# Will this change to a Trainium2 kernel pass its check?

The kernel runs 4 model parts in a row (aimv2, gmlpb, mamba370, rnnt) on the 8 cores of one Trainium2 chip. It is written with Tile and Bass and kept as a source tree under src/, which a build step joins into one file. The check builds it, runs it in the instruction-level simulator with the race detector on, and compares the outputs with a reference. The source before the change passes.

## The change

~~~diff
--- a/src/aimv2/dense.py
+++ b/src/aimv2/dense.py
@@ -8,7 +8,7 @@
 from src.gmlpb.loads import constants
 from src.gmlpb.position import Turn, pad
 from src.mamba370 import weights
-ISSUE = {1: "down01", 2: "win1", 4: "win2", 5: "win0"}
+ISSUE = {1: "down01", 2: "wout0"}
 def dense(k):
     nc = k.nc
     with section(k, "aimv2_dense"):
@@ -20,7 +20,7 @@
         own.last_root()
         c = own.sums(1)
         k.pe.hold(nc.sync, c)
-        k.stream.issue("wpg")
+        k.stream.issue("win2")
         ready = [own.last_turn(k.bank[6])]
         own.root()
         turn.tiles(k.bank[4:6], 0)
@@ -29,7 +29,6 @@
         gate_up.ahead(k, 0, (k.bank[0], k.bank[1]))
         ready += own.turn((k.bank[7], k.bank[6]))
         gate_up.ahead(k, 1, (k.bank[2], k.bank[3]))
-        k.stream.take(nc.vector)
         nc.scalar.preload_act_table_set(SILU)
         for _ in range(2):
             copied = turn.copy(nc.scalar, k.act)
@@ -41,8 +40,6 @@
                 k.stream.issue(ISSUE[g])
             if g == 1:
                 weights.halves(k)
-            if 2 <= g <= 4:
-                weights.fold(k, g - 2)
         ready = gate_up.gate_up(k, ready, behind)
         nc.scalar.preload_act_table_set(LN_EXP)
         k.act(nc.scalar.activation(k["hf"][:], k["hdt"][:, 1, :], ACT.Exp))
@@ -52,6 +49,7 @@
         counts = [first_sums(k, 0, bank, cols=cols, late=(gate_up.GROUPS[-1][0], ready[-1])) for bank, cols in pieces]
         sums = gate_up.later(k, 0, (k.bank[1], k.bank[2]))
         ready = dense_in.norm_in(k, [(lambda i=i, p=p: first_out(k, 0, *p, counts[i]), p[1]) for i, p in enumerate(pieces)], k.bank[4])
+        k.stream.issue("wpg")
         nc.scalar.preload_act_table_set(GELU)
         left = gate_up.later_out(k, 0, (k.bank[1], k.bank[2]), sums)
         k.io[0].hold(nc.tensor, rows)
--- a/src/common/outputs.py
+++ b/src/common/outputs.py
@@ -27,12 +27,10 @@
         return gather(k, ("y1_all", 768, 512, _tokens(k["y1"], ABC)))
 def store_early(k, y1):
     mark = k.nc.dram_tensor("mark", [1, 16], BF16)
-    behind = k.nc.sync.dma_start(out=mark[:, :], in_=k["recv5_1"][0:1, 0, 0, 0:16])
-    with k.tc.issue_after(behind.ins):
+    with k.tc.issue_after(k.nc.sync.dma_start(out=mark[:, :], in_=k["recv5_1"][0:1, 0, 0, 0:16]).ins):
         store(k, k.outs[1], y1[:])
-    return behind
-def late(k, behind):
-    with k.tc.issue_after(behind.ins):
+def late(k, after):
+    with k.tc.issue_after(after.ins):
         y0, = gather(k, ("y0_all", 768, 1024, _tokens(k["y0_0"], ABC)))
     store(k, k.outs[0][0:768, :], y0[:])
     y2, = gather(k, ("y2_all", 512, 1024, _tokens(k["y2"], AB)))
--- a/src/common/vectors.py
+++ b/src/common/vectors.py
@@ -11,6 +11,7 @@
     "ucols": (CONST + 1152, [128, 14], F32),
     "bsrep": (CONST + 768, [97, 192], BF16),
     "skip": (CONST + 4288, [128, 2], BF16),
+    "skipf": (CONST + 1216, [128, 2], F32),
     "hdt": (CONST + 4320, [128, 2, 4], BF16),
     "hf": (CONST + 4352, [128, 4], F32),
     "h0": (CONST + 1664, [SEQ, 512], BF16),
--- a/src/gmlpb/dense_out.py
+++ b/src/gmlpb/dense_out.py
@@ -3,6 +3,7 @@
 from src.common.pe import Feed, warm
 from src.common.section import behind, finished, section
 from src.mamba370.own import norm_in, turned
+from src.mamba370.weights import fold
 def dense_out(k):
     nc, pe, dve = k.nc, k.pe, k.dve
     with section(k, "gmlpb_out"):
@@ -21,7 +22,7 @@
                     dve.hold(nc.tensor, dve(nc.vector.tensor_tensor(prod[half, tiles], k["recv3_1"][half].rearrange("p (j i) t -> p i j t", i=2)[:, i], u[half, tiles], ALU.mult)))
             if g == 0:
                 dve.hold(nc.sync)
-                k.stream.issue("rback0")
+                k.stream.issue("down10")
             for t in range(4 * g, 4 * g + 4):
                 mm = nc.tensor.matmul(k.bank[5][0:ABC, :], prod[:, t, :], k[f"wout{t // 6}"][:, t % 6, :], start=False, stop=t == 11)
         c = pe(mm)
@@ -39,6 +40,7 @@
         first = first_sums(k, 1, k.bank[7], 0, 8)
         rest.drain()
         summed = pe.n
+        fold(k, 2)
         pe.hold(nc.vector, first)
         first_part(k, k.bank[7])
         release(k, 0)
--- a/src/gmlpb/spatial.py
+++ b/src/gmlpb/spatial.py
@@ -2,7 +2,7 @@
 from src.common.dims import ALU
 from src.common.section import behind, finished, section
 from src.gmlpb.config import parts
-from src.mamba370.weights import tap_diagonals
+from src.mamba370.weights import fold, tap_diagonals
 def spatial(k):
     nc, pe = k.nc, k.pe
     with section(k, "gmlpb_spatial"):
@@ -17,6 +17,7 @@
                     if not started:
                         started = True
                         pe.hold(nc.sync, pe(mm))
+                        k.stream.take(nc.vector)
                         k.stream.issue("wout1")
                 pe.hold(nc.vector, pe(mm))
                 out, off = (t.rearrange("p (c t) -> p c t", c=4) for t in (ps[:, 0:384], k["goff"][:, q, 384 * th:384 * th + 384]))
@@ -26,8 +27,10 @@
         for b in range(4):
             finished(k, f"bank{b}", (pe, pe.n), copied[b])
         behind(k)
-        k.dve.hold(nc.vector)
+        k.dve.hold(nc.scalar)
         tap_diagonals(k)
+        for part in range(2):
+            fold(k, part)
         sums = gate_up.later(k, 2, (k.bank[5], k.bank[6]))
         gate_up.later_out(k, 2, (k.bank[5], k.bank[6]), sums)
 
--- a/src/mamba370/sequence.py
+++ b/src/mamba370/sequence.py
@@ -1,6 +1,5 @@
-from src.aimv2.down import first_out, first_pieces
 from src.common.lanes import Steps
-from src.common.pe import Feed, warm
+from src.common.pe import warm
 from src.common.section import behind, finished, section
 from src.mamba370 import link, steps
 from src.mamba370.mix import Mix
@@ -73,27 +72,21 @@
         link.values(k, s, bank[7])
         mix.near(2)
         mix.product(0)
-        s.need(nc.tensor, "behind")
-        tail = Feed(first_pieces(k, 1, bank[0], 8))
-        tail.take(2)
         mix.cut(3)
         mix.join(1)
         mix.far(2)
         mix.product(1)
-        tail.take(2)
         p.silu("z1")
         p.tanh("z0")
         mix.near(3)
         mix.join(2)
         mix.far(3)
         mix.product(2)
-        tail.take(3)
         p.silu("z0")
         mix.finish(0)
         part.square(0)
         for t in range(4):
             part.product(t, 0)
-        tail.take(3)
         mix.join(3)
         mix.product(3)
         mix.finish(1)
@@ -116,8 +109,6 @@
             finished(k, f"send5_{i}", *[s.at[f"O{t}"] for t in tiles], *([s.at["Q"]] if i == 1 else []))
         k.stream.release("mwo", *s.at["Y7"])
         behind(k)
-        tail.drain()
-        first_out(k, 1, bank[0])
         s.need(nc.tensor, "O3")
         warm(k, k.bank[7], 1)
 
--- a/src/mamba370/weights.py
+++ b/src/mamba370/weights.py
@@ -1,9 +1,10 @@
-from src.common.dims import ALU
+from src.common.dims import ACT, ALU
 from src.common.vectors import column
 def halves(k):
     taps = column(k, "taps", 16)
     k.dve.hold(k.nc.vector)
     k.dve(k.nc.vector.tensor_scalar(taps, taps, 0.5, None, ALU.mult))
+    k.dve(k.nc.vector.tensor_copy(k["skipf"][:], k["skip"][:]))
     k.dve(k.nc.vector.tensor_scalar(k["ghalf"][:], column(k, "mamba370_g_a", 8)[:, 4:8], 0.5, None, ALU.mult))
 def fold(k, part):
     nc, dve, wf, cols = k.nc, k.dve, k["wf"], column(k, "mamba370_g_a", 8)
@@ -18,10 +19,10 @@
         last = nc.vector.scalar_tensor_tensor(wf[:, kt, lo:lo + n], src[:, kt + 4, 0:n], g[:, kt:kt + 1], wf[:, kt, lo:lo + n], ALU.mult, ALU.add)
     k.stream.release(name, dve, dve(last), last=part > 0)
 def tap_diagonals(k):
-    nc = k.nc
+    act, ident = k.nc.scalar.activation, k["ident"][:]
     for j in range(16):
-        last = nc.vector.tensor_scalar(k["dtap"][:, j, :], k["ident"][:], column(k, "taps", 16)[:, j:j + 1], None, ALU.mult)
+        last = act(k["dtap"][:, j, :], ident, ACT.Copy, scale=column(k, "taps", 16)[:, j:j + 1])
     for f in range(2):
-        last = nc.vector.tensor_scalar(k["dskip"][:, f, :], k["ident"][:], k["skip"][:, f:f + 1], None, ALU.mult)
-    k.dve(last)
+        last = act(k["dskip"][:, f, :], ident, ACT.Copy, scale=k["skipf"][:, f:f + 1])
+    k.act(last)
 
--- a/src/rnnt/last.py
+++ b/src/rnnt/last.py
@@ -1,4 +1,4 @@
-from src.aimv2.down import release, rest_out, rest_sums
+from src.aimv2.down import first_out, first_pieces, release, rest_out, rest_sums
 from src.common.dims import LN_EXP, SIGMOID
 from src.common.pe import Feed, warm
 from src.common.section import behind, finished, section
@@ -21,7 +21,8 @@
         ready = own.add(k, scale, k.bank[2], summed, "y2T0")
         driven = drive.drive(k, ready)
         k.pool.hold(nc.vector, padded)
-        at, rest = {}, Feed(rest_sums(k, k.bank[0], 8, 22))
+        at, left = {}, Feed(first_pieces(k, 1, k.bank[0], 8))
+        rest = Feed(rest_sums(k, k.bank[3], 8, 22))
         def between(i):
             if i in LOADS:
                 k.pe.hold(nc.sync)
@@ -30,22 +31,26 @@
                 at["rows"] = own.rows(k, at.get("second", ready), k.bank[2], f"y2T{i // 4}")
             if i in (1, 2):
                 at["sums"] = own.add_up(k, i + 1, k.bank[3])
-            if i:
+            left.take(4)
+            if i == 3:
+                at["left"] = k.pe.n
+            if i > 2:
                 rest.take(1)
-            if i == 7:
-                at["rest"] = k.pe.n
-                release(k, 1, 2)
             if i == 8:
                 mlp.early(k, k.dve.n)
             if i == 9:
-                warm(k, k.bank[3], 2)
+                at["rest"] = k.pe.n
+                release(k, 1, 2)
+                warm(k, k.bank[2], 2)
         def after(i):
             if i in (0, 4):
                 own.rows_out(k, at["rows"], k.bank[2], i // 4)
-            if i == 7:
-                rest_out(k, k.bank[0], at["rest"], "y0_1")
             if i == 2:
                 at["second"] = own.add(k, scale, k.bank[3], at["sums"], "y2T1")
+            if i == 3:
+                first_out(k, 1, k.bank[0], count=at["left"])
+            if i == 9:
+                rest_out(k, k.bank[3], at["rest"], "y0_1")
         end = loop.loop(k, driven, first_n, between, after)
         nc.scalar.preload_act_table_set(LN_EXP)
         end = mlp.mlp(k, end)
--- a/src/rnnt/mlp.py
+++ b/src/rnnt/mlp.py
@@ -19,7 +19,7 @@
     nc, pe, act, dve = k.nc, k.pe, k.act, k.dve
     x, wide = _input(k), lambda t: t.unsqueeze(1).to_broadcast([128, 4, 64])
     bo = column(k, "rnnt_b_o", 4).unsqueeze(2).to_broadcast([128, 4, 64])
-    warm(k, k.bank[3], 1)
+    warm(k, k.bank[2], 1)
     pe.hold(nc.vector, c)
     c = dve(nc.vector.tensor_tensor(k["rxb"][:], x, bo, ALU.add))
     dve(nc.vector.tensor_tensor(k["x3"][:], x, bo, ALU.add))
@@ -27,7 +27,7 @@
     for j in range(4):
         last = nc.tensor.matmul(k.bank[1][:, 0:64], k["ones"][:], k["rxb"][:, j, :], start=j == 0, stop=j == 3)
     c = pe(last)
-    warm(k, k.bank[3], 3)
+    warm(k, k.bank[2], 3)
     pe.hold(nc.vector, c)
     dve.hold(nc.vector)
     c = dve(nc.vector.scalar_tensor_tensor(k["xc"][:], wide(k.bank[1][:, 0:64]), -1 / DIM, k["x3"][:], ALU.mult, ALU.add))
@@ -46,7 +46,7 @@
     for part in ("rxb", "xlo"):
         for j in range(4):
             _rows(k, j // 2, slice(128 * (j % 2), 128 * (j % 2) + 128), k[part][:, j, :], k["ident"][:], part == "rxb" and j % 2 == 0)
-    warm(k, k.bank[3], 2)
+    warm(k, k.bank[2], 2)
     dve.hold(nc.vector, gained)
     g, b = k["xg"], column(k, "rnnt_b_m", 4)
     dve(nc.vector.tensor_tensor(g[:], g[:], wide(k["xrs"][:]), ALU.mult))
--- a/src/schedule.py
+++ b/src/schedule.py
@@ -10,19 +10,19 @@
 from src.mamba370.sequence import sequence
 from src.rnnt.last import last
 from src.rnnt import loads as rnnt_loads
-LOADS = [*gmlpb_loads.POSITION, *aimv2_loads.FIRST[:11], mamba_loads.W_IN[0], *aimv2_loads.FIRST[11:], *mamba_loads.W_IN[1:],
-         *aimv2_loads.DOWN[0], *gmlpb_loads.W_IN, *gmlpb_loads.W_OUT, aimv2_loads.DOWN[1][0], *mamba_loads.W_OUT, rnnt_loads.GATES[2],
-         *aimv2_loads.DOWN[1][1:], rnnt_loads.GATES[3], *rnnt_loads.GATES[:2], *rnnt_loads.DENSE]
-SLOT = [*range(13),
-        0, 13, 1,
-        2, 3,
-        4, 5, 6,
-        7, 0, 2,
-        14, 8,
-        9, 13, 2,
-        10, 11, 12,
-        7, 14,
-        1, 8, 0, 3, 4]
+LOADS = [*gmlpb_loads.POSITION, *aimv2_loads.FIRST, *gmlpb_loads.W_IN[:2], *aimv2_loads.DOWN[0], gmlpb_loads.W_IN[2], gmlpb_loads.W_OUT[0],
+         *mamba_loads.W_IN, gmlpb_loads.W_OUT[1], aimv2_loads.DOWN[1][0], *mamba_loads.W_OUT, *rnnt_loads.GATES[2:], *rnnt_loads.GATES[:2],
+         *aimv2_loads.DOWN[1][1:], *rnnt_loads.DENSE]
+SLOT = [*range(14), 1,
+        0, 2,
+        4, 5, 6, 7,
+        14,
+        8, 9, 3,
+        10, 11,
+        0,
+        2, 7, 8, 14,
+        12, 13,
+        1, 9, 10, 4, 11]
 def run(k):
     attention(k)
     turn = "R e S t -> S e R t"
@@ -36,9 +36,12 @@
     arrived = k.nc.gpsimd.tensor_copy(k["ghalf"][0:1, 0:1], k["recv4"][0:1, 0, 0, 0:1])
     early = outputs.gather_early(k, arrived)
     sequence(k)
-    for h in range(2):
-        exchange.send(k, *[(k[f"recv5_{i}"][:], k[f"send5_{i}"][:], "R p S q l -> S p R q l") for i in range(2 * h, 2 * h + 2)])
-    behind = outputs.store_early(k, *early)
+    part = lambda i: (k[f"recv5_{i}"][:], k[f"send5_{i}"][:], "R p S q l -> S p R q l")
+    exchange.send(k, part(0), part(1))
+    arrived = k.nc.gpsimd.tensor_copy(k["ghalf"][0:1, 1:2], k["recv5_1"][0:1, 0, 0, 0:1])
+    with k.tc.issue_after(arrived.ins):
+        exchange.send(k, part(2), part(3))
+    outputs.store_early(k, *early)
     last(k)
-    outputs.late(k, behind)
+    outputs.late(k, arrived)
 
~~~

## Review

The change moves the order of weight loads and their slots, the calls of fold from src/mamba370/weights.py, the tap and skip diagonals and the second half of the down product. Which files does src/ hold?

~~~text
$ wc -l src/*
     1 src/NAME
    78 src/aimv2/attend.py
   108 src/aimv2/attention.py
     8 src/aimv2/config.py
    81 src/aimv2/dense.py
    43 src/aimv2/down.py
    69 src/aimv2/gate_up.py
    31 src/aimv2/loads.py
    44 src/aimv2/norm.py
    49 src/aimv2/plan.py
    61 src/aimv2/project.py
    43 src/aimv2/qkv.py
    40 src/aimv2/scores.py
   206 src/build.py
    19 src/common/arena.py
    40 src/common/consts.py
    10 src/common/dims.py
    22 src/common/exchange.py
    36 src/common/kit.py
    42 src/common/lanes.py
    15 src/common/norms.py
    43 src/common/outputs.py
    40 src/common/pe.py
    31 src/common/section.py
    44 src/common/stream.py
    52 src/common/vectors.py
     7 src/gmlpb/config.py
    68 src/gmlpb/dense_in.py
    50 src/gmlpb/dense_out.py
    30 src/gmlpb/loads.py
    29 src/gmlpb/offset.py
    27 src/gmlpb/plan.py
    30 src/gmlpb/position.py
    32 src/gmlpb/spatial.py
    28 src/main.py
     4 src/mamba370/config.py
    33 src/mamba370/link.py
    12 src/mamba370/loads.py
    52 src/mamba370/mix.py
    46 src/mamba370/own.py
    34 src/mamba370/partial.py
    53 src/mamba370/plan.py
    48 src/mamba370/project.py
   122 src/mamba370/sequence.py
    55 src/mamba370/steps.py
    26 src/mamba370/weights.py
     3 src/rnnt/config.py
    26 src/rnnt/drive.py
    53 src/rnnt/last.py
    14 src/rnnt/loads.py
    61 src/rnnt/loop.py
    98 src/rnnt/mlp.py
    21 src/rnnt/plan.py
    43 src/schedule.py
  2361 total
~~~

The listing shows the files of src/, among them src/common/stream.py with 44 lines. How does the weight stream in src/common/stream.py issue, take and release the slots?

~~~text
$ cat -n src/common/stream.py | sed -n '1,44p'
1	from src.common.arena import RING, SLOT, SLOTS
2	from src.common.lanes import Lane
3	from src.common.section import finished
4	class Stream:
5	    def __init__(self, k, loads, slots):
6	        self.k, self.loads, self.next = k, loads, 0
7	        self.lane = [Lane(k.tc, f"slot{s}") for s in range(SLOTS + 1)]
8	        self.slot = {load[0]: s for load, s in zip(loads, slots, strict=True)}
9	        self.holder, self.freed = {}, set()
10	        self.credit, self.arrival = {}, {}
11	        k.lanes += self.lane
12	        k.loose |= set(self.lane)
13	    def restart(self):
14	        self.credit, self.arrival = {}, {}
15	    def take(self, engine):
16	        name, shape, _ = self.loads[self.next]
17	        s = self.slot[name]
18	        old = self.holder.get(s)
19	        assert old is None or old in self.freed, f"{name} would overwrite {old}, which is still in use"
20	        for lane, count in self.credit.pop(s, ()):
21	            lane.hold(engine, count)
22	        self.holder[s] = name
23	        self.next += 1
24	        return self.k.place(name, RING + SLOT * s, shape)
25	    def issue(self, upto):
26	        k = self.k
27	        while upto not in self.holder.values() or self.holder[self.slot[upto]] != upto:
28	            name, _, parts = self.loads[self.next]
29	            t, lane = self.take(k.nc.sync), self.lane[self.slot[name]]
30	            for where, src in parts(k):
31	                lane.dma(k.nc.sync.dma_start(out=t[where], in_=src))
32	            self.arrival[name] = lane.n
33	            finished(k, name, (lane, lane.n))
34	    def ready(self, engine, *names):
35	        for name in names:
36	            if name in self.arrival:
37	                self.lane[self.slot[name]].hold(engine, self.arrival[name])
38	    def release(self, name, lane, count, last=True):
39	        s = self.slot[name]
40	        arrived = [(self.lane[s], self.arrival[name])] if name in self.arrival else []
41	        finished(self.k, name, *arrived, (lane, count))
42	        if last:
43	            self.credit[s] = ((lane, count),)
44	            self.freed.add(name)
~~~

The new SBUF tile skipf sits at CONST + 1216. Which tiles in src/common/vectors.py share these bytes?

~~~text
$ cat -n src/common/vectors.py | sed -n '1,52p'
1	import concourse.bass as bass
2	from src.common.arena import CONST
3	from src.common.dims import BF16, F32, SEQ
4	from src.common.pe import flip, flip_out
5	FIRST = {"gmlpb_g_a0": 0, "gmlpb_b_a0": 4, "mamba370_g_a": 8, "mamba370_g_o": 16, "taps": 18, "rnnt_g_m": 34, "rnnt_b_m": 38, "rnnt_b_mup": 42, "rnnt_b_in": 58, "rnnt_b_o": 70}
6	ROWS = 74
7	PLAN = {
8	    "rows": (CONST + 3488, [ROWS, 128], BF16),
9	    "cols": (CONST + 1280, [128, ROWS], F32),
10	    "urows": (CONST + 4032, [14, 128], BF16),
11	    "ucols": (CONST + 1152, [128, 14], F32),
12	    "bsrep": (CONST + 768, [97, 192], BF16),
13	    "skip": (CONST + 4288, [128, 2], BF16),
14	    "hdt": (CONST + 4320, [128, 2, 4], BF16),
15	    "hf": (CONST + 4352, [128, 4], F32),
16	    "h0": (CONST + 1664, [SEQ, 512], BF16),
17	    "ghalf": (CONST + 4640, [128, 4], F32),
18	}
19	def column(k, name, n):
20	    return k["cols"][:, FIRST[name]:FIRST[name] + n]
21	def load(k, lane, pid):
22	    nc, ins, rows = k.nc, k.ins, k["rows"]
23	    start = nc.gpsimd.dma_start
24	    for name, lo in FIRST.items():
25	        if name != "taps":
26	            src = ins[name].rearrange("(k p) -> k p", p=128)
27	            lane.dma(start(out=rows[lo:lo + src.shape[0], :], in_=src))
28	    taps, lo = ins["mamba370_taps"], FIRST["taps"]
29	    for f in range(2):
30	        lane.dma(start(out=rows[lo + 4 * f:lo + 4 * f + 4, :], in_=taps[:, bass.ds(pid * 256 + 128 * f, 128)]))
31	        lane.dma(start(out=rows[lo + 8 + 4 * f:lo + 12 + 4 * f, :], in_=taps[:, 2048 + 128 * f:2176 + 128 * f]))
32	    b_in = ins["gmlpb_b_in0"][0:1536]
33	    lane.dma(start(out=k["urows"][0:8, :], in_=b_in.rearrange("(c f) -> c f", f=192)[:, 0:128]))
34	    lane.dma(start(out=k["urows"][8:12, :].rearrange("j (h f) -> j h f", h=2), in_=b_in.rearrange("(j h f) -> j h f", h=2, f=192)[:, :, 128:192]))
35	    g, b = (ins[f"gmlpb_{n}_s0"][bass.ds(pid * 192, 192)] for n in "gb")
36	    lane.dma(start(out=k["urows"][12:13, :], in_=g[0:128].unsqueeze(0)))
37	    for i in range(2):
38	        lane.dma(start(out=k["urows"][13:14, 64 * i:64 * i + 64], in_=g[128:192].unsqueeze(0)))
39	    lane.dma(start(out=k["bsrep"][0:96, :], in_=b.partition_broadcast(96)))
40	    lane.dma(start(out=k["prow"][96:97, :], in_=ins["gmlpb_b_pos0"].rearrange("t o -> o t")))
41	    for h in range(4):
42	        out = k["skip"][64 * (h % 2):64 * (h % 2) + 64, h // 2:h // 2 + 1]
43	        lane.dma(start(out=out, in_=ins["mamba370_skip"][h:h + 1].partition_broadcast(64), allow_slow_non_contiguous=True))
44	    for i, n in enumerate(("dt_bias", "a_log")):
45	        lane.dma(start(out=k["hdt"][:, i, :], in_=ins[f"mamba370_{n}"].partition_broadcast(128)))
46	    lane.dma(start(out=k["h0"][:], in_=ins["rnnt_h0"]))
47	    return lane.n
48	def turn(k, banks):
49	    view, c = flip(k, banks[0], k["rows"], ROWS, 1)
50	    flip_out(k, k["cols"][:].unsqueeze(1), view, c)
51	    view, c = flip(k, banks[1], k["urows"], 14, 1)
52	    flip_out(k, k["ucols"][:].unsqueeze(1), view, c)
~~~

The plan for the mamba370 tiles has 53 lines. Where do dtap, dskip and the send5 and recv5 tiles lie?

~~~text
$ cat -n src/mamba370/plan.py | sed -n '1,53p'
1	from src.common.arena import CONST, EXTRA, RECV
2	from src.common.arena import WORK as W
3	from src.common.dims import AB, BF16, CORES, F32
4	from src.mamba370.config import DIM, T
5	PLAN = {
6	    "dtap": (W + 41856, [128, 16, 128], BF16),
7	    "dskip": (W + 45952, [128, 2, 128], BF16),
8	    "hn": (W + 16896, [AB, 512], BF16),
9	    "mjunk": (W + 17920, [AB, 512], BF16),
10	    "send4": (W + 18944, [128, 4, AB], BF16),
11	    "mstats": (W + 64896, [128, 8], F32),
12	    "recv4": (RECV + 8704, [128, CORES, 4, AB], BF16),
13	    "mhT": (W + 20448, [128, 4, T], BF16),
14	    "pre": (W + 24544, [128, 4, 516], BF16),
15	    "u": (W + 28672, [128, 4, T], BF16),
16	    "zs": (W + 9728, [128, 2, T], BF16),
17	    **{n: (CONST + 2688 + 64 * i, [128, 4, 4], F32) for i, n in enumerate(("xb", "ab", "da", "runp"))},
18	    "parts": (CONST + 3744, [128, 4, 12], BF16),
19	    "runt": (CONST + 3840, [128, 4, 4], F32),
20	    "run3": (W + 47872, [12, T], BF16),
21	    "runc": (W + 51968, [128, 4, 4], F32),
22	    "dtc": (W + 52032, [128, 4, 4], F32),
23	    "vd": (W + 52096, [128, 4, 4, 64], BF16),
24	    "gt": (W + 54144, [128, 1280], BF16),
25	    "fd0": (W + 56704, [128, 1280], BF16),
26	    "fd1": (W + 16896, [128, 1280], BF16),
27	    "lt0": (W + 59264, [128, 1280], BF16),
28	    "lt1": (W + 61824, [128, 1280], BF16),
29	    "dg0": (W + 6144, [128, 4, 128], F32),
30	    "dg1": (W + 49920, [128, 4, 128], F32),
31	    "th0": (W, [128, T], BF16),
32	    "th1": (W + 1024, [128, T], BF16),
33	    "th2": (W + 2048, [128, T], BF16),
34	    "th3": (W + 3072, [128, T], BF16),
35	    "gated0": (EXTRA + 6144, [128, CORES, AB], BF16),
36	    "gated1": (EXTRA + 7168, [128, CORES, AB], BF16),
37	    "msq0": (W + 30720, [128, CORES, AB], BF16),
38	    "msq1": (W + 31744, [128, CORES, AB], BF16),
39	    "send5_0": (W + 24576, [128, CORES, 2, AB], BF16),
40	    "send5_1": (W + 26624, [128, CORES, 3, AB], BF16),
41	    "send5_2": (W, [128, CORES, 2, AB], BF16),
42	    "send5_3": (W + 2048, [128, CORES, 2, AB], BF16),
43	    "recv5_0": (RECV, [128, CORES, 2, AB], BF16),
44	    "recv5_1": (RECV + 2048, [128, CORES, 3, AB], BF16),
45	    "recv5_2": (RECV + 5120, [128, CORES, 2, AB], BF16),
46	    "recv5_3": (RECV + 12800, [128, CORES, 2, AB], BF16),
47	    "y2": (W + 22528, [AB, DIM], BF16),
48	    "y1T": (W + 19712, [128, 4, AB], BF16),
49	    "mrs": (W + 6144, [128, AB], F32),
50	    "mpart": (W + 6400, [128, 4, AB], F32),
51	    "y2T0": (W + 7424, [128, 4, AB], BF16),
52	    "y2T1": (W + 8192, [128, 4, AB], BF16),
53	}
~~~

The plan in src/common/vectors.py gives skipf 1216 to 1224 within CONST, beside ucols at 1152 plus 14 times 4, ending at 1208, and cols from 1280; bsrep ends at 768 plus 384, or 1152, so skipf shares no byte with these. What waits do the lanes in src/common/lanes.py put in?

~~~text
$ cat -n src/common/lanes.py | sed -n '1,42p'
1	class Lane:
2	    def __init__(self, tc, name):
3	        self.sem, self.n, self.seen = tc.alloc_semaphore(name), 0, {}
4	    def restart(self):
5	        self.n, self.seen = 0, {}
6	    def __call__(self, inst, by=1):
7	        inst.then_inc(self.sem, by)
8	        self.n += by
9	        return self.n
10	    def dma(self, inst):
11	        return self(inst, 16)
12	    def hold(self, engine, count=None):
13	        count = self.n if count is None else count
14	        if count > self.seen.get(engine.engine, 0):
15	            engine.wait_ge(self.sem, count)
16	            self.seen[engine.engine] = count
17	class Ring:
18	    def __init__(self, items):
19	        self.items, self.turn = list(items), -1
20	        self.credit = [None] * len(self.items)
21	    def take(self, *engines):
22	        self.turn += 1
23	        credit = self.credit[self.turn % len(self.items)]
24	        for lane, count in credit or ():
25	            for engine in engines:
26	                lane.hold(engine, count)
27	        return self.items[self.turn % len(self.items)]
28	    def give(self, *credit):
29	        self.credit[self.turn % len(self.items)] = credit
30	class Steps:
31	    def __init__(self, k):
32	        self.k, self.at, self.reader = k, {}, {}
33	    def need(self, engine, *names):
34	        for name in names:
35	            lane, count = self.at[name]
36	            lane.hold(engine, count)
37	    def mark(self, name, lane, inst):
38	        self.at[name] = (lane, lane(inst))
39	    def take(self, engine, buffer, reader):
40	        if buffer in self.reader:
41	            self.need(engine, self.reader[buffer])
42	        self.reader[buffer] = reader
~~~

The new code calls first_pieces, first_out, rest_sums, rest_out and release in other places. How are they written, and which bank, tile and count does each use?

~~~text
$ cat -n src/aimv2/down.py | sed -n '1,43p'
1	from src.common.dims import ABC, ALU, D
2	from src.common.pe import Feed
3	from src.common.section import finished
4	TILES = 22
5	def first_pieces(k, n, bank, lo=0, hi=TILES, cols=slice(0, 512), late=(TILES, 0)):
6	    nc = k.nc
7	    for f in range(lo, hi):
8	        if f == late[0]:
9	            k.dve.hold(nc.tensor, late[1])
10	        k.stream.ready(nc.tensor, f"down{n}{f // 8}")
11	        last = nc.tensor.matmul(bank[0:ABC, cols], k["hid"][:, f, 0:ABC], k[f"down{n}{f // 8}"][:, f % 8, cols], start=f == lo, stop=f == hi - 1)
12	        if f == hi - 1:
13	            k.pe(last)
14	        yield
15	def first_sums(k, *args, **kwargs):
16	    Feed(first_pieces(k, *args, **kwargs)).drain()
17	    return k.pe.n
18	def first_part(k, bank):
19	    finished(k, ["x1_0", "x1p"], (k.dve, k.dve(k.nc.vector.tensor_tensor(k["x1p"][:], bank[0:ABC, :], k["x1_0"][:, 512:1024], ALU.add))))
20	def first_out(k, n, bank, cols=slice(0, 512), count=None):
21	    k.pe.hold(k.nc.vector, count)
22	    place = slice(512 * n + cols.start, 512 * n + cols.stop)
23	    x = k["x1p"][:, cols] if n else k["x1_0"][:, place]
24	    c = k.dve(k.nc.vector.tensor_tensor(k["y0_0"][:, place], bank[0:ABC, cols], x, ALU.add))
25	    finished(k, "y0_0", (k.dve, c))
26	    return c
27	def rest_sums(k, bank, lo, hi):
28	    nc = k.nc
29	    for f in range(lo, hi):
30	        for n in range(2):
31	            k.stream.ready(nc.tensor, f"down{n}{f // 8}")
32	            last = nc.tensor.matmul(bank[D * n:D * n + D, :], k["hid"][:, f, ABC:ABC + D], k[f"down{n}{f // 8}"][:, f % 8, :], start=f == lo, stop=f == hi - 1)
33	        if f == hi - 1:
34	            k.pe(last)
35	        if f % 2:
36	            yield
37	def release(k, *pieces):
38	    for j in pieces:
39	        for n in range(2):
40	            k.stream.release(f"down{n}{j}", k.pe, k.pe.n)
41	def rest_out(k, bank, count, name):
42	    k.pe.hold(k.nc.vector, count)
43	    finished(k, name, (k.dve, k.dve(k.nc.vector.tensor_tensor(k[name][:], bank[:], k["x1_1"][:], ALU.add))))
~~~

The old last section takes rest_sums in bank 0 and the new one in bank 3 after first_pieces. What is the whole of the old src/rnnt/last.py?

~~~text
$ cat -n src/rnnt/last.py | sed -n '1,53p'
1	from src.aimv2.down import release, rest_out, rest_sums
2	from src.common.dims import LN_EXP, SIGMOID
3	from src.common.pe import Feed, warm
4	from src.common.section import behind, finished, section
5	from src.mamba370 import own
6	from src.rnnt import drive, loop, mlp
7	LOADS = {0: "rup1", 1: "rdn0", 3: "rdn1"}
8	def last(k):
9	    nc = k.nc
10	    with section(k, "last"):
11	        nc.scalar.preload_act_table_set(LN_EXP)
12	        drive.bias_columns(k)
13	        state = loop.first(k, k.bank[5])
14	        drive.biases(k, state)
15	        first_n = loop.early(k, state)
16	        padded = k.pool(nc.gpsimd.memset(k["trC"][:], 0.0))
17	        own.add_up(k, 0, k.bank[2])
18	        scale = own.scale(k, k.bank[3])
19	        summed = own.add_up(k, 1, k.bank[2])
20	        nc.scalar.preload_act_table_set(SIGMOID)
21	        ready = own.add(k, scale, k.bank[2], summed, "y2T0")
22	        driven = drive.drive(k, ready)
23	        k.pool.hold(nc.vector, padded)
24	        at, rest = {}, Feed(rest_sums(k, k.bank[0], 8, 22))
25	        def between(i):
26	            if i in LOADS:
27	                k.pe.hold(nc.sync)
28	                k.stream.issue(LOADS[i])
29	            if i in (0, 4):
30	                at["rows"] = own.rows(k, at.get("second", ready), k.bank[2], f"y2T{i // 4}")
31	            if i in (1, 2):
32	                at["sums"] = own.add_up(k, i + 1, k.bank[3])
33	            if i:
34	                rest.take(1)
35	            if i == 7:
36	                at["rest"] = k.pe.n
37	                release(k, 1, 2)
38	            if i == 8:
39	                mlp.early(k, k.dve.n)
40	            if i == 9:
41	                warm(k, k.bank[3], 2)
42	        def after(i):
43	            if i in (0, 4):
44	                own.rows_out(k, at["rows"], k.bank[2], i // 4)
45	            if i == 7:
46	                rest_out(k, k.bank[0], at["rest"], "y0_1")
47	            if i == 2:
48	                at["second"] = own.add(k, scale, k.bank[3], at["sums"], "y2T1")
49	        end = loop.loop(k, driven, first_n, between, after)
50	        nc.scalar.preload_act_table_set(LN_EXP)
51	        end = mlp.mlp(k, end)
52	        finished(k, "y3", (k.dve, end))
53	        behind(k)
~~~

The hazards so far are bank 3 in the last section at step 3, x1p, hid and y0_0 living into that section, rest_out at step 9, and dtap on the scalar engine. Does src/rnnt/loop.py make the tensor engine wait on the vector engine between after(2) and between(3)?

~~~text
$ cat -n src/rnnt/loop.py | sed -n '1,61p'
1	from src.common.dims import ACT, ALU, SEQ, STEPS
2	from src.common.pe import flip, mm
3	from src.rnnt import drive
4	R, N, Z, DRIVE_N = 4, 1, 6, 5
5	BACK = ((R, 0), (N, 2), (Z, 1))
6	def _sums(k, bank, i):
7	    if bank == N:
8	        return k.bank[N][:, 0:4 * SEQ].rearrange("p (t b) -> p t b", t=4)
9	    return _slot(drive.sums(k, bank), i)
10	def _slot(t, i):
11	    return t[:, :, SEQ * i:SEQ * i + SEQ]
12	def _back(k, bank, gate, state, i):
13	    out = _sums(k, bank, i)
14	    for t in range(4):
15	        for kt in range(4):
16	            last = mm(k, out[:, t], k[f"rback{kt // 2}"][:, kt % 2, gate, 128 * t:128 * t + 128], state[:, kt, :], bank == N and t == kt == 0, kt == 3)
17	    return k.pe(last)
18	def first(k, bank):
19	    nc, dve = k.nc, k.dve
20	    view, c = flip(k, bank, k["h0"][:], SEQ, 4)
21	    k.pe.hold(nc.vector, c)
22	    dve(nc.vector.tensor_copy(k["h0T"][:], view))
23	    return dve(nc.vector.tensor_copy(k["state0"][:], view))
24	def early(k, ready):
25	    k.dve.hold(k.nc.tensor, ready)
26	    k.stream.ready(k.nc.tensor, "rback0", "rback1")
27	    return {bank: _back(k, bank, gate, k["h0T"], 0) for bank, gate in BACK}[N]
28	def loop(k, driven, first_n, between, after):
29	    nc, pe, act, dve = k.nc, k.pe, k.act, k.dve
30	    rg, zg, ng, rn, rn2, gap, part = (k[n] for n in ("rg", "zg", "ng", "rn", "rn2", "gap", "part"))
31	    done, moved = {R: driven["r"], N: max(first_n, driven["n"]), Z: driven["z"]}, 0
32	    for i in range(STEPS):
33	        old, new = k[f"state{i % 2}"], k[f"state{1 - i % 2}"]
34	        if i:
35	            dve.hold(nc.tensor, moved)
36	            done = {bank: _back(k, bank, gate, _slot(k["trC"], i - 1), i) for bank, gate in BACK}
37	        pe.hold(nc.scalar, done[R])
38	        c = act(nc.scalar.activation(rg[:], _sums(k, R, i), ACT.Sigmoid))
39	        act.hold(nc.vector, c)
40	        pe.hold(nc.vector, done[N])
41	        dve(nc.vector.tensor_tensor(rn[:], rg[:], _sums(k, N, i), ALU.mult))
42	        dve.hold(nc.vector)
43	        c = dve(nc.vector.tensor_tensor(rn2[:], rn[:], _sums(k, DRIVE_N, i), ALU.add))
44	        dve.hold(nc.scalar, c)
45	        c = act(nc.scalar.activation(ng[:], rn2[:], ACT.Tanh))
46	        pe.hold(nc.scalar, done[Z])
47	        read = act(nc.scalar.activation(zg[:], _sums(k, Z, i), ACT.Sigmoid))
48	        act.hold(nc.vector, c)
49	        dve(nc.vector.tensor_tensor(gap[:], old[:], ng[:], ALU.subtract))
50	        act.hold(nc.vector, read)
51	        dve.hold(nc.vector)
52	        dve(nc.vector.tensor_tensor(part[:], zg[:], gap[:], ALU.mult))
53	        dve.hold(nc.vector)
54	        moved = dve(nc.vector.tensor_tensor(_slot(k["trC"], i), ng[:], part[:], ALU.add))
55	        if i + 1 < STEPS:
56	            dve(nc.vector.tensor_tensor(new[:], ng[:], part[:], ALU.add))
57	        between(i)
58	        after(i)
59	    for h in range(2):
60	        k.stream.release(f"rback{h}", pe, pe.n)
61	    return moved
~~~

The bank 3 hazard needs both sides. Which lane counts and holds do add_up, add, rows and rows_out in src/mamba370/own.py use?

~~~text
$ cat -n src/mamba370/own.py | sed -n '1,46p'
1	from src.common.dims import AB, ALU, BF16, CORES
2	from src.common.pe import flip, flip_out, mm
3	from src.common.norms import rstd
4	from src.common.section import finished
5	from src.mamba370.config import INNER
6	def norm_in(k, ready, bank):
7	    nc, dve, act, y, st = k.nc, k.dve, k.act, k["y1"], k["mstats"]
8	    dve.hold(nc.vector, ready)
9	    c = dve(nc.vector.scalar_tensor_tensor(k["mjunk"][:], y[0:AB, :], 1 / 512, y[0:AB, :], ALU.mult, ALU.mult, accum_out=st[0:AB, 0:1]))
10	    act.hold(nc.vector, rstd(k, st[0:AB, 1:2], st[0:AB, 0:1], [(dve, c)]))
11	    c = dve(nc.vector.tensor_scalar(k["hn"][:], y[0:AB, :], st[0:AB, 1:2], None, ALU.mult))
12	    dve.hold(nc.tensor, c)
13	    view, c = flip(k, bank, k["hn"][:], AB, 4)
14	    return flip_out(k, k["send4"][:], view, c)
15	def turned(k, ready, bank):
16	    k.dve.hold(k.nc.tensor, ready)
17	    view, c = flip(k, bank, k["y1"][0:AB, :], AB, 4)
18	    k.pe.hold(k.nc.scalar, c)
19	    return k.act(k.nc.scalar.copy(k["y1T"][:], view))
20	def scale(k, bank):
21	    for c in range(CORES):
22	        last = mm(k, bank[:, 0:AB], k["ones"][:], k["recv5_1"][:, c, 2, :], c == 0, c == CORES - 1)
23	    return rstd(k, k["mrs"][:], bank[:, 0:AB], [(k.pe, k.pe(last))], 1 / INNER)
24	def add_up(k, piece, bank):
25	    out = _tiles(bank)[:, 2 * (piece % 2):2 * (piece % 2) + 2]
26	    for c in range(CORES):
27	        last = mm(k, out, k["ident"][:], k[f"recv5_{piece}"][:, c, 0:2, :], piece % 2 == c == 0, c == CORES - 1)
28	    return k.pe(last)
29	def _tiles(bank):
30	    return bank[:, 0:4 * AB].rearrange("p (t a) -> p t a", t=4)
31	def add(k, scale, bank, count, name):
32	    nc, dve, part = k.nc, k.dve, k["mpart"]
33	    k.act.hold(nc.vector, scale)
34	    k.pe.hold(nc.vector, count)
35	    dve(nc.vector.tensor_tensor(part[:], _tiles(bank), k["mrs"][:].unsqueeze(1).to_broadcast([128, 4, AB]), ALU.mult))
36	    dve.hold(nc.vector)
37	    return dve(nc.vector.tensor_tensor(k[name][:], part[:], k["y1T"][:], ALU.add))
38	def rows(k, ready, bank, name):
39	    k.dve.hold(k.nc.tensor, ready)
40	    ps = bank[:].bitcast(BF16)
41	    for t in range(4):
42	        last = k.nc.tensor.transpose(ps[0:AB, 128 * t:128 * t + 128], k[name][:, t, :], k["ident"][:])
43	    return k.pe(last)
44	def rows_out(k, count, bank, half):
45	    k.pe.hold(k.nc.vector, count)
46	    finished(k, "y2", (k.dve, k.dve(k.nc.vector.tensor_copy(k["y2"][:, 512 * half:512 * half + 512], bank[:].bitcast(BF16)[0:AB, 0:512]))))
~~~

The tiles x1p, x1_1 and hid are now read until a later point, and y0_0 and y0_1 are written later. Where does src/aimv2/plan.py place them?

~~~text
$ cat -n src/aimv2/plan.py | sed -n '1,49p'
1	from src.aimv2.config import DIM, T, TILES
2	from src.common.arena import CONST, EXTRA, RECV
3	from src.common.arena import WORK as W
4	from src.common.dims import ABC, BF16, D, F32, OWN
5	XN, PT = 4, 8
6	PLAN = {
7	    "hT": (W, [128, 8, T], BF16),
8	    "wqkv": (W + 20480, [128, 3, 8, 128], BF16),
9	    "qT": (W + 26624, [128, T], BF16),
10	    "kT": (W + 29184, [128, T], BF16),
11	    "v": (W + 31744, [128, 10, 132], BF16),
12	    "garows": (W + 34400, [128, 8], BF16),
13	    "ga": (W + 34400 + 256, [128, 8], F32),
14	    "stats1": (W + 34688, [128, 2, 16], F32),
15	    "junk": (W + 34816, [128, DIM], BF16),
16	    "squares": (W + 31744, [128, DIM], BF16),
17	    **{f"xn{i}": (W + 36864 + 2048 * i, [128, DIM], BF16) for i in range(XN)},
18	    **{f"xt{i}": (W + 45056 + 2048 * i, [128, DIM], BF16) for i in range(TILES)},
19	    **{f"pT{i}": (W + 38912 + 1024 * i, [128, 512], BF16) for i in range(PT)},
20	    "diag": (W + 47104, [128, 4, 128], BF16),
21	    "nmb0": (W + 48128, [128, 512], BF16),
22	    "nmb1": (W + 49152, [128, 512], BF16),
23	    "mixn": (W + 50176, [128, 4, 128], BF16),
24	    "send1a": (RECV + 14848, [128, 8, ABC], BF16),
25	    "send1b": (EXTRA + 6144, [128, 8, D], BF16),
26	    "mx": (CONST + 5216, [128, 10, 4], F32),
27	    "nm": (CONST + 5376, [128, 10], F32),
28	    "rinv": (CONST + 5440, [128, 12], F32),
29	    "recv1a": (RECV, [128, 8, ABC], BF16),
30	    "recv1b": (RECV + 1536, [128, 8, D], BF16),
31	    "x1_0": (W, [ABC, DIM], F32),
32	    "x1_1": (W + 4096, [128, 512], F32),
33	    "h2_0": (W + 6144, [ABC, DIM], BF16),
34	    "h2_1": (W + 8192, [128, 512], BF16),
35	    "h2T": (W + 9216, [128, 8, OWN], BF16),
36	    "y0_0": (W + 12352, [ABC, DIM], BF16),
37	    "y0_1": (W + 14400, [128, 512], BF16),
38	    "stats2": (W + 15424, [128, 16], F32),
39	    "hid": (W + 32768, [128, 22, OWN], BF16),
40	    "sg0": (W + 39808, [128, 3, OWN], BF16),
41	    "sg1": (W + 40768, [128, 3, OWN], BF16),
42	    "x1p": (W + 39808, [ABC, 512], F32),
43	    "dth": (W + 15488, [128, 5, D], BF16),
44	    "dpart": (W + 55968, [128, 5, D], F32),
45	    "xo_0": (W + 59136, [ABC, DIM], BF16),
46	    "xo_1": (W + 61184, [128, 512], BF16),
47	    "gm_0": (W + 62208, [ABC, DIM], BF16),
48	    "gm_1": (W + 64256, [128, 512], BF16),
49	}
~~~

src/rnnt/loop.py line 35 holds the tensor engine at moved, set at line 54 before after(2) runs own.add on bank 3. So between(3) shows no wait that covers this read. The plan puts x1p at W + 39808, 2048 bytes. Does a tile in src/rnnt/plan.py lie on x1p, hid, x1_1 or y0_1?

~~~text
$ cat -n src/rnnt/plan.py | sed -n '1,21p'
1	from src.common.arena import CONST
2	from src.common.arena import WORK as W
3	from src.common.dims import BF16, F32, SEQ
4	PLAN = {
5	    "rbias": (W + 44160, [128, 12], BF16),
6	    "h0T": (W + 44192, [128, 4, SEQ], BF16),
7	    **{n: (W + 44256 + 96 * i, [128, 4, SEQ], F32) for i, n in enumerate(("state0", "state1", "rg", "zg", "ng", "rn", "rn2", "gap", "part"))},
8	    "trC": (W + 53536, [128, 4, 64], BF16),
9	    "bmd": (CONST + 4672, [128, 256], BF16),
10	    "x3": (W + 54048, [128, 4, 64], F32),
11	    "rxb": (W + 55072, [128, 4, 64], BF16),
12	    "rhT": (W + 55584, [128, 4, 64], BF16),
13	    "rtmp": (W + 56096, [128, 4, 64], F32),
14	    "rhid": (W + 57120, [128, 16, 64], BF16),
15	    "y3": (W + 59168, [128, 256], BF16),
16	    "xlo": (W + 59680, [128, 4, 64], BF16),
17	    "xc": (W + 60192, [128, 4, 64], F32),
18	    "xg": (W + 61216, [128, 4, 64], F32),
19	    "xsq": (W + 62240, [128, 4, 64], BF16),
20	    "xrs": (W + 62752, [128, 64], F32),
21	}
~~~

A missing wait on bank 3 counts only if the race detector judges PSUM by order of waits. What do docs/ say on the race detector?

~~~text
$ grep -rnE '[Rr]ace.?(detect|cond|check)|happens.before|vector.clock' docs
(library or docs, not printed)
~~~

src/rnnt/plan.py shows no tile over x1p (39808 to 41856). docs/trainium-docs/memories/02-psum.md line 206 says unordered accesses of two engines to one bank and quadrant are reported. Does the check report the unordered accesses to bank 3 in the last section?

## Verdict

1. The change moves first_pieces of down1 into the last section in bank 0, and rest_sums from bank 0 to bank 3, with the first take at step 3.
2. skipf fills CONST 1216 to 1224, between ucols (ends 1208) and cols (1280). x1p, W + 39808 to 41856, meets no rnnt tile and ends where dtap begins.
3. The slot refills, the scalar engine's Copy with a column scale, and dense_out.py were not fully read and stay open.
4. Bank 3: between(2) runs add_up(3) on the tensor engine. after(2) then runs own.add, whose first vector instruction (own.py line 35) reads bank 3. Before, at step 3, nothing wrote bank 3; rest_sums wrote bank 0.
5. Now between(3) runs rest.take(1), a tensor write to bank 3. The step's wait (loop.py line 35) is on moved, set at line 54 of step 2, before after(2). The vector count of own.add is higher, so it is not covered. first_pieces and rest_sums add only stream waits, on loads. The hold on at["second"] comes with own.rows at step 4, too late.
6. The vector read and the tensor write of bank 3 are thus unordered; docs on PSUM say the detector reports that as a conflict. This weighs most: data race.

Forecast: data race.

## The check

~~~text
tile_stack_aimv2_gmlpb_mamba370_rnnt.py: 52 modules, 2210 lines
E   concourse.bass_interp.WorkerRaceCondition: Worker process crashed during simulation: 1 (exit code 1), 2 (exit code 1), 3 (exit code 1), 4 (exit code 1), 5 (exit code 1), 6 (exit code 1), 8 (exit code 1)
E   Worker 1 raised bass_rust.PsumBankConflict: PSUM bank conflict (core 0): PE WRITE(bank3) and the earlier DVE READ(bank3) both use PSUM bank 3, partitions 0-31, and nothing orders them: the earlier instruction is DVE instruction #248 and engine PE is only synchronized with DVE instructions through #246. Two engines may not access one 2048-byte PSUM bank within the same 32-partition quadrant at the same time, reads included and whether or not their bytes overlap (here partitions 0-127 on DVE and 0-63 on PE): the bank is one single-ported RAM per partition and the hardware does not arbitrate. On trn2 the NEFF runs to completion and NRT reports TRAINIUM_NC_ERROR_TYPE_PSUM_COLLISION (NRT_EXEC_COMPLETED_WITH_ERR, code 1004), a colliding read can return corrupted data and a colliding Activation or DVE write is mostly dropped; measured for every pairing of a PE write, an Activation read or write and a DVE read or write in one block, clean across quadrants and across banks. Order the two with a semaphore wait, or put them on different banks. (neuron-cc's scheduler fences such pairs, in a 
E   Prior Instruction I-3920 : DVE TensorTensor wait:S[pe]>=248 out=[dt.float32@timed_kernel/mpart_3654_set:[[256, 128], [1, 256]]] in=[dt.float32@bank3_set:[[512, 128], [1, 256]], dt.float32@timed_kernel/mrs_3640_set:[[64, 128], [0, 4], [1, 64]]] op=AluOpType.mult  update:S[dve]++1 layer=timed_kernel
E   Current Instruction I-3998 :  PE Matmult wait:S[slot5]>=32 out=[dt.float32@bank3_set:[[512, 64], [1, 512]]] in=[dt.bfloat16@timed_kernel/down01_1640_set:[[4096, 128], [1, 512]], dt.bfloat16@timed_kernel/hid_1517_set+1376:[[3520, 128], [1, 64]]] start_tensor_calc=True stop_tensor_calc=False tile_size=(128, 64) tile_position=(0, 0)  layer=timed_kernel
E   Prior READ AP: PhysicalAccessPattern(ap=[[512, 128], [1, 256]], offset=0, dtype=dt.float32, dynamic_ap_info=None, memref='bank3', memsetref='bank3_set', shape_register=None, bass_ap=None)
E   Current WRITE AP: PhysicalAccessPattern(ap=[[512, 64], [1, 512]], offset=0, dtype=dt.float32, dynamic_ap_info=None, memref='bank3', memsetref='bank3_set', shape_register=None, bass_ap=None)
E   Prior Instruction Traceback:
E     File "test_sim_stack_aimv2_gmlpb_mamba370_rnnt.py", line 1161, in test_tile_stack_aimv2_gmlpb_mamba370_rnnt
E       _rtest()
E     File "test_sim_stack_aimv2_gmlpb_mamba370_rnnt.py", line 867, in test_tile_stack_aimv2_gmlpb_mamba370_rnnt
E       _ret = tile_stack_aimv2_gmlpb_mamba370_rnnt_kernel(tc, ins, outs)
E     File "src/main.py:28, in tile_stack_aimv2_gmlpb_mamba370_rnnt_kernel
E       schedule__run(k)
E     File "src/schedule.py:45, in schedule__run
E       rnnt_last__last(k)
E     File "src/rnnt/last.py:54, in rnnt_last__last
E       end = rnnt_loop__loop(k, driven, first_n, between, after)
E     File "src/rnnt/loop.py:58, in rnnt_loop__loop
E       after(i)
E     File "src/rnnt/last.py:49, in after
E       at["second"] = mamba370_own__add(k, scale, k.bank[3], at["sums"], "y2T1")
E     File "src/mamba370/own.py:35, in mamba370_own__add
E       dve(nc.vector.tensor_tensor(part[:], mamba370_own___tiles(bank), k["mrs"][:].unsqueeze(1).to_broadcast([128, 4, common_dims__AB]), common_dims__ALU.mult))
E   Current Instruction Traceback:
E     File "test_sim_stack_aimv2_gmlpb_mamba370_rnnt.py", line 1161, in test_tile_stack_aimv2_gmlpb_mamba370_rnnt
E       _rtest()
E     File "test_sim_stack_aimv2_gmlpb_mamba370_rnnt.py", line 867, in test_tile_stack_aimv2_gmlpb_mamba370_rnnt
E       _ret = tile_stack_aimv2_gmlpb_mamba370_rnnt_kernel(tc, ins, outs)
E     File "src/main.py:28, in tile_stack_aimv2_gmlpb_mamba370_rnnt_kernel
E       schedule__run(k)
E     File "src/schedule.py:45, in schedule__run
E       rnnt_last__last(k)
E     File "src/rnnt/last.py:54, in rnnt_last__last
E       end = rnnt_loop__loop(k, driven, first_n, between, after)
E     File "src/rnnt/loop.py:57, in rnnt_loop__loop
E       between(i)
E     File "src/rnnt/last.py:38, in between
E       rest.take(1)
E     File "src/common/pe.py:27, in take
E       next(self.queue[0])
E     File "src/aimv2/down.py:32, in aimv2_down__rest_sums
E       last = nc.tensor.matmul(bank[common_dims__D * n:common_dims__D * n + common_dims__D, :], k["hid"][:, f, common_dims__ABC:common_dims__ABC + common_dims__D], k[f"down{n}{f // 8}"][:, f % 8, :], start=f == lo, stop=f == hi - 1)
E   (The other workers' errors are in this exception's `raised`, and on stderr.)
1 failed
~~~

## Finding the cause

The check answered that a PsumBankConflict on bank 3 is reported, between own.add at after(2) and the first matmul of rest_sums at between(3). A wait of the tensor engine on the count that own.add returned would order the two. Does the kernel pass with this wait placed after the last pieces of down1?

The message names DVE instruction 248, the first tensor_tensor of own.add (src/mamba370/own.py line 35), reading bank 3 at after(2), and a tensor-engine matmul of rest_sums (src/aimv2/down.py line 32) writing bank 3 at between(3). The tensor engine is only synchronized with DVE instructions through #246. At step 3 its hold in src/rnnt/loop.py line 35 is on moved, set at line 54 in step 2; the new state, one further count, follows at line 56, and own.add comes after that. The hold call on at["second"] stands in own.rows, which is called at step 4; by then line 35 of that step has held the tensor engine at the moved of step 3, a later count. The change set this off by giving rest_sums bank 3 instead of bank 0 and taking its first piece at step 3, through "if i > 2: rest.take(1)".

~~~diff
--- a/src/rnnt/last.py
+++ b/src/rnnt/last.py
@@ -34,6 +34,7 @@
             left.take(4)
             if i == 3:
                 at["left"] = k.pe.n
+                k.dve.hold(nc.tensor, at["second"])
             if i > 2:
                 rest.take(1)
             if i == 8:
~~~

The tensor engine waits at step 3, after the last piece of down1, for own.add's count, so the bank 3 conflict should go. The run likely passes, since no other order is touched; the scalar Copy with a column scale and the unread dense_out.py remain the less certain parts.

~~~text
tile_stack_aimv2_gmlpb_mamba370_rnnt.py: 52 modules, 2211 lines
Relative error of output 0 in the simulator: 3.362e-03
Relative error of output 1 in the simulator: 5.265e-03
Relative error of output 2 in the simulator: 7.131e-03
Relative error of output 3 in the simulator: 8.382e-03
1 passed
~~~

## Why

In src/rnnt/last.py the change gives rest_sums bank 3 instead of bank 0 and takes its first piece in between(3). In after(2), own.add reads bank 3 on the vector engine. The tensor engine's hold at step 3, loop.py line 35, is on moved, counted before that read. The check reported PsumBankConflict: DVE instruction 248 against a synchronization through 246. With k.dve.hold(nc.tensor, at["second"]) before rest.take at step 3 and nothing else altered, the kernel passed, which isolates the missing order.

In these runs a hold on moved did not cover a bank 3 read issued after it was counted; what held was a later vector count before the next bank 3 write: before the change the moved of step 3, held at step 4, ahead of the warm at step 9; in the passing version at["second"], held at step 3.

Read before the verdict: src/common/stream.py:1-44, src/common/vectors.py:1-52, src/mamba370/plan.py:1-53, src/common/lanes.py:1-42, src/aimv2/down.py:1-43, src/rnnt/last.py:1-53, src/rnnt/loop.py:1-61, src/mamba370/own.py:1-46, src/aimv2/plan.py:1-49, src/rnnt/plan.py:1-21.
